# Will this change to a Trainium2 kernel pass its check?

The kernel runs 3 model parts in a row (pe, gru, lumina) on the 8 cores of one Trainium2 chip. It is written with Tile and Bass and kept as a source tree under src/, which a build step joins into one file. The check builds it, runs it in the instruction-level simulator with the race detector on, and compares the outputs with a reference. The source before the change passes.

## The change

~~~diff
--- a/src/common/banks.py
+++ b/src/common/banks.py
@@ -17,8 +17,9 @@
     ("up", (0, 1, 2, 3, 6, 7, 4, 5), "up", "up", ("mod",)),
     ("down", (0, 1, 2, 3), "down", "down", ()),
     ("rows0", (4, 7), "gru_out", "gru_out", ()),
-    ("gate_a", (0, 1), "gru", "gru", ()),
-    ("gate_b", (2, 3), "gru", "gru", ()),
+    ("gate_rx", (0, 1), "gru", "gru", ()),
+    ("gate_z", (2, 3), "gru", "gru", ()),
+    ("gate_h", (4,), "gru", "gru", ()),
     ("state", (5, 6), "down", "gru", ()),
     ("warm_gru", (7,), "gru", "gru", ()),
     ("rows1_late", (0, 1), "gru_out", "gru_out", ()),
--- a/src/gru/layer.py
+++ b/src/gru/layer.py
@@ -1,7 +1,6 @@
 from src.common import banks, tables
 from src.common.lines import Batch
 from src.gru import load, output, state, steps
-from src.gru.config import KC
 def prefetch(k):
     up = k.up_done
     for items, mark in ((load.input_weights(k), up[0]), (load.recurrent_weights(k), up[3]), (load.output_weights(k), up[5])):
@@ -15,17 +14,15 @@
     return batch
 class Entry:
     def __init__(self, k, small):
-        self.k, self.g, self.small, self.spread = k, steps.Steps(), small, None
+        self.k, self.g, self.small, self.blank = k, steps.Steps(), small, state.blank(k)
     def chunk(self, c, mark):
         if c == 0:
-            steps.first_state(self.k, self.g, self.small)
-        if c < KC:
-            self.spread = state.spread_input(self.k, c, mark)
+            state.first(self.k, self.g, self.small, self.blank)
         self.last = mark
 def run(k, entry, between=()):
     sb, g = k.sb, entry.g
-    steps.run(k, g, entry.spread, entry.last, between)
+    steps.run(k, g, entry.last, between)
     tables.use(k, tables.ATTENTION)
-    late = output.rows(k, g, 4, 2, banks.of("rows1_late")[0], [(k.dve, g.mul_n[5])], sb.g_y1[:, 1])
+    late = output.rows(k, g, 4, 2, banks.of("rows1_late")[0], [(k.dve, g.added[5])], sb.g_y1[:, 1])
     return g, late, lambda: output.rows(k, g, 0, 4, banks.of("rows1_early")[0], [(k.act, k.act.n)], sb.g_y1[:, 0])
 
--- a/src/gru/output.py
+++ b/src/gru/output.py
@@ -1,20 +1,24 @@
 from src.common.names import P
 from src.gru.config import FIRST_BLOCK, KC, SEQ
+def trail(sb, c, pair):
+    at = 64 * pair + 48
+    return sb.g_hT[:, c].rearrange("p s b -> p (s b)")[:, at : at + 32]
 def rows(k, g, first, steps, bank, free, out):
     nc, sb = k.nc, k.sb
     n, x0 = steps * SEQ, SEQ * (FIRST_BLOCK + first)
     ps = sb.bank(bank, 2)[0:n]
     for line, mark in free:
         k.pe.after(line, mark)
-    k.pe.after(k.dve, g.compact[first + steps - 1])
+    k.pe.after(k.act, g.heads[first + steps])
+    k.pe.after(k.dve, g.tails[first + steps])
     for i in range(8):
         k.stream.wait(k.pe, f"g_w_o{i}")
     marks = []
     for at, width in ((0, 512), (512, 256)):
         cols = slice(at, at + width)
         for c in range(KC):
-            lhs = sb.g_hC[:, c, first : first + steps].rearrange("p s b -> p (s b)")
-            nc.tensor.matmul(ps[:, cols], lhsT=lhs, rhs=sb.g_w_o[:, c, cols], start=(c == 0), stop=False)
+            for i in range(steps // 2):
+                nc.tensor.matmul(ps[32 * i : 32 * i + 32, cols], lhsT=trail(sb, c, first // 2 + i), rhs=sb.g_w_o[:, c, cols], start=(c == 0), stop=False)
         for c in range(at // P, (at + width) // P):
             nc.tensor.matmul(ps[:, c * P : (c + 1) * P], lhsT=sb.pe_y0[:, c, x0 : x0 + n], rhs=sb.k_ident[:, :], start=False, stop=False)
         inst = nc.tensor.matmul(ps[:, cols], lhsT=sb.k_ones[0:1, 0:n], rhs=sb.g_b_o[:, cols], start=False, stop=True)
--- a/src/gru/plan.py
+++ b/src/gru/plan.py
@@ -1,24 +1,25 @@
 from src.common.names import BF, F32, P
-from src.pe.plan import A0
+from src.pe.plan import A0, W_DN
 W0 = 4096
 G0 = A0 + 29184 + 10240
 ROWS = (
     ("g_w_in", W0, (P, 6, 2304), BF, "down", "gru"),
     ("g_w_back", W0 + 27648, (P, 6, 2304), BF, "down", "gru"),
     ("g_w_o", W0 + 55296, (P, 6, 768), BF, "down", "l_wo"),
-    ("g_h", G0, (P, 2, 192), F32, "down", "gru"),
+    ("g_h", G0, (P, 192), F32, "down", "gru"),
+    ("g_hs", G0 + 768, (P, 192), F32, "gru", "gru"),
     ("g_hb", G0 + 1536, (P, 192), BF, "down", "gru"),
-    ("g_hT", G0 + 1920, (P, 6, 7, 32), BF, "down", "gru_out"),
-    ("g_xT", G0 + 4608, (P, 6, 6, 32), BF, "down", "gru_out"),
+    ("g_hT", G0 + 1920, (P, 6, 7, 32), BF, "down", "l_wo"),
+    ("g_zh", G0 + 4608, (P, 192), F32, "gru", "gru"),
+    ("g_nu", G0 + 5376, (P, 192), F32, "gru", "gru"),
+    ("g_zhb", G0 + 6144, (P, 192), BF, "gru", "gru"),
+    ("g_nub", G0 + 6528, (P, 192), BF, "gru", "gru"),
     ("g_b_in", G0 + 6912, (1, 2304), BF, "down", "gru"),
     ("g_b_o", G0 + 11520, (1, 768), BF, "down", "l_wo"),
     ("g_r", A0 + 25856, (P, 192), F32, "gru", "gru"),
     ("g_z", A0 + 26624, (P, 192), F32, "gru", "gru"),
-    ("g_xn", A0 + 34688, (P, 2, 192), F32, "gru", "gru"),
-    ("g_u", A0 + 28160, (P, 192), F32, "gru", "gru"),
-    ("g_t", A0 + 28928, (P, 192), F32, "gru", "gru"),
-    ("g_n", A0 + 29696, (P, 192), F32, "gru", "gru"),
-    ("g_hC", A0 + 33536, (P, 6, 6, 16), BF, "gru", "l_wo"),
-    ("g_y1", A0 + 30464, (P, 2, 768), BF, "gru", "l_wo"),
+    ("g_n", A0 + 27392, (P, 192), F32, "gru", "gru"),
+    ("g_t", A0 + 28160, (P, 192), F32, "gru", "gru"),
+    ("g_y1", W_DN + 16384, (P, 2, 768), BF, "gru", "l_wo"),
 )
 
--- a/src/gru/state.py
+++ b/src/gru/state.py
@@ -1,29 +1,46 @@
 from src.common import banks
-from src.common.names import P
-from src.gru.config import EACH, FIRST_BLOCK, SEQ, STEPS
+from src.common.names import ALU, P
+from src.gru.config import EACH, GROUPS, SEQ
 BANK_A, BANK_B = banks.of("state")
-def spread_input(k, c, mark):
-    sb = k.sb
-    src = sb.pe_y0[:, c, SEQ * FIRST_BLOCK : SEQ * (FIRST_BLOCK + STEPS)].rearrange("p (s b) -> p s b", b=SEQ)
-    dst = sb.g_xT[:, c].rearrange("p s (two b) -> p s two b", two=2)
-    k.dve.after(k.dve, mark)
-    return k.dve.mark(k.nc.vector.tensor_copy(dst, src.unsqueeze(2).broadcast_to([P, STEPS, 2, SEQ])))
-def compact(k, g, s):
-    k.dve.after(k.act, g.heads[s + 1])
-    k.dve.after(k.dve, g.tails[s + 1])
-    return k.dve.mark(k.nc.vector.tensor_copy(k.sb.g_hC[:, :, s], k.sb.g_hT[:, :, s + 1, 0:SEQ]))
-def turn(k, s, ready):
+SWAP = [(i + 16) % 32 for i in range(32)]
+def columns(matrix, parity, groups=slice(0, GROUPS)):
+    return matrix.rearrange("p (j two b) -> p j two b", j=GROUPS, two=2)[:, groups, parity]
+def turn_part(k, part, matrix, parity, first, last):
     nc, sb = k.nc, k.sb
-    a, b = sb.bank_bf(BANK_A)[:, 0:P], sb.bank_bf(BANK_B)[:, 0:P]
-    for line, mark in ready:
-        k.pe.after(line, mark)
-    first = k.pe.mark(nc.tensor.transpose(a, sb.g_hb[:, 0:P], sb.k_ident[:, :]))
-    nc.tensor.transpose(b[0:64], sb.g_hb[:, P:EACH], sb.k_ident[:, :])
-    second = k.pe.mark(nc.tensor.transpose(b[64:128], sb.g_hb[:, P:EACH], sb.k_ident[:, :]))
-    k.act.after(k.pe, first)
-    head = k.act.mark(nc.scalar.copy(sb.g_hT[:, 0:4, s], a.rearrange("p (j b) -> p j b", b=32)))
-    tail = b.rearrange("p (pair odd b) -> p pair odd b", odd=2, b=32)
-    k.dve.after(k.pe, second)
-    nc.vector.tensor_copy(sb.g_hT[0:64, 4:6, s], tail[0:64, :, 0])
-    return second, head, k.dve.mark(nc.vector.tensor_copy(sb.g_hT[64:128, 4:6, s], tail[64:128, :, 1]))
+    flags = dict(start=first, stop=last, skip_group_check=True)
+    a, b = sb.bank(BANK_A)[:, 0 : GROUPS * SEQ], sb.bank(BANK_B)[:, 0 : 2 * SEQ]
+    head = k.pe.mark(nc.tensor.matmul(a, lhsT=part[:, 0:P], rhs=columns(matrix, parity), **flags))
+    for odd in range(2):
+        inst = nc.tensor.matmul(b[64 * odd : 64 * odd + 64], lhsT=part[:, P:EACH], rhs=columns(matrix, parity, slice(odd, GROUPS, 2)), **flags)
+    return head, k.pe.mark(inst)
+def keep_turned(k, g, s, marks):
+    nc, sb = k.nc, k.sb
+    at = SEQ * (s % 2)
+    dst = sb.g_hT[:, :, s, at : at + SEQ]
+    k.act.after(k.pe, marks[0])
+    g.heads[s] = k.act.mark(nc.scalar.copy(dst[:, 0:4], sb.bank(BANK_A)[:, 0 : GROUPS * SEQ].rearrange("p (j b) -> p j b", b=SEQ)))
+    k.dve.after(k.pe, marks[1])
+    g.tails[s] = k.dve.mark(nc.vector.tensor_copy(dst[:, 4:6], sb.bank(BANK_B)[:, 0 : 2 * SEQ].rearrange("p (c b) -> p c b", b=SEQ)))
+def first(k, g, small, blank):
+    small.done(k.dve)
+    small.done(k.pe)
+    g.state[-1] = k.dve.mark(k.nc.vector.tensor_copy(k.sb.g_h[:, :], k.sb.g_hb[:, :]))
+    k.act.after(k.pool, blank)
+    k.dve.after(k.pool, blank)
+    keep_turned(k, g, 0, turn_part(k, k.sb.g_hb, k.sb.k_ident, 0, True, True))
+def blank(k):
+    return k.pool.chain(k.nc.gpsimd.memset(k.sb.g_hT[:, :, :, :], 0.0))
+def turn(k, g, s, zh, new):
+    sb, parity = k.sb, (s - 1) % 2
+    k.pe.after(k.act, zh)
+    turn_part(k, sb.g_zhb, sb.k_ident, parity, True, False)
+    k.pe.after(k.dve, new)
+    keep_turned(k, g, s, turn_part(k, sb.g_nub, sb.k_minus[:, :], parity, False, True))
+def keep(k, g, s):
+    nc, sb = k.nc, k.sb
+    g.read[s] = k.dve.chain(minus_new(k, sb.g_nu[:, :]))
+    k.dve.chain(nc.vector.tensor_sub(sb.g_hs[:, :], sb.g_zh[:, :], sb.g_nu[:, :]))
+    g.state[s] = k.dve.mark(nc.vector.stream_shuffle(sb.g_h[:, :], sb.g_hs[:, :], SWAP))
+def minus_new(k, out):
+    return k.nc.vector.scalar_tensor_tensor(out=out, in0=k.sb.g_z[:, :], scalar=1.0, in1=k.sb.g_n[:, :], op0=ALU.subtract, op1=ALU.mult)
 
--- a/src/gru/steps.py
+++ b/src/gru/steps.py
@@ -2,103 +2,92 @@
 from src.common.names import ACT
 from src.common.warm import warm
 from src.gru import state
-from src.gru.config import EACH, GROUPS, KC, STEPS
-BANKS_A, BANKS_B, BANK_SPARE = banks.of("gate_a"), banks.of("gate_b"), banks.of("warm_gru")
-AHEAD = 3
-GATES = {"r": slice(0, 1), "z": slice(1, 2), "r n": slice(0, 3, 2), "z n": slice(1, 3)}
+from src.gru.config import EACH, FIRST_BLOCK, GROUPS, KC, SEQ, STEPS
+BANKS_RX, BANKS_Z, BANK_H, BANK_SPARE = banks.of("gate_rx"), banks.of("gate_z"), banks.of("gate_h"), banks.of("warm_gru")
+GATES = {"r": slice(0, 1), "z": slice(1, 2), "n": slice(2, 3), "r n": slice(0, 3, 2)}
+FILL = ((5, 1), (7, 1))
 class Steps:
     def __init__(self):
-        self.sig_z, self.mul_n, self.copied, self.turned, self.heads, self.tails = {}, {}, {}, {}, {}, {}
-        self.new, self.compact = {}, {}
-def products(k, lhs, w, gates, out, start, bias=None, chunks=range(KC)):
-    nc, cols = k.nc, GATES[gates]
+        self.heads, self.tails, self.state, self.read, self.added = {}, {}, {}, {}, {}
+def by_gate(k, lhs, rows, gates, out, start, stop):
+    cols = GATES[gates]
     n = EACH * len(range(3)[cols])
-    for c in chunks:
-        by_gate = w[:, c].rearrange("p (g n) -> p g n", g=3)
-        for j in range(GROUPS):
-            rhs = by_gate[:, cols, EACH * j : EACH * (j + 1)]
-            inst = nc.tensor.matmul(out[32 * j : 32 * j + 32, 0:n], lhsT=lhs[:, c], rhs=rhs, start=start and c == 0, stop=c == KC - 1, skip_group_check=True)
-    if bias is not None:
-        by_gate = bias.rearrange("p (g n) -> p g n", g=3)
-        for j in range(GROUPS):
-            rhs = by_gate[:, cols, EACH * j : EACH * (j + 1)]
-            inst = nc.tensor.matmul(out[32 * j : 32 * j + 32, 0:n], lhsT=k.sb.k_ones[0:1, 0:32], rhs=rhs, start=False, stop=True, skip_group_check=True)
+    gate = rows.rearrange("p (g n) -> p g n", g=3)
+    for j in range(GROUPS):
+        rhs = gate[:, cols, EACH * j : EACH * (j + 1)]
+        inst = k.nc.tensor.matmul(out[32 * j : 32 * j + 32, 0:n], lhsT=lhs, rhs=rhs, start=start, stop=stop, skip_group_check=True)
+    return inst
+def input_pieces(k, pair, gates, out, start=True):
+    sb, x0 = k.sb, SEQ * (FIRST_BLOCK + 2 * pair)
+    calls = [
+        lambda c=c: by_gate(k, sb.pe_y0[:, c, x0 : x0 + 2 * SEQ], sb.g_w_in[:, c], gates, out, start and c == 0, False)
+        for c in range(KC)
+    ]
+    return [*calls, lambda: by_gate(k, sb.k_ones[0:1, 0:32], sb.g_b_in[:, :], gates, out, False, True)]
+def pair_pieces(k, pair):
+    rx, z = k.sb.bank(BANKS_RX[pair % 2]), k.sb.bank(BANKS_Z[pair % 2])
+    return [*input_pieces(k, pair, "r n", rx), *input_pieces(k, pair, "z", z)]
+def of_state(k, s, gate, out, start):
+    for c in range(KC):
+        inst = by_gate(k, k.sb.g_hT[:, c, s], k.sb.g_w_back[:, c], gate, out, start and c == 0, c == KC - 1)
     return k.pe.mark(inst)
-def input_r(k, g, s, part):
-    sb = k.sb
-    k.pe.after(k.dve, g.mul_n.get(s - 2))
-    chunks, bias = (range(AHEAD), None) if part == 0 else (range(AHEAD, KC), sb.g_b_in[:, :])
-    products(k, sb.g_xT[:, :, s], sb.g_w_in, "r", sb.bank(BANKS_A[s % 2]), True, bias, chunks)
-def input_zn(k, g, s):
-    sb = k.sb
-    k.pe.after(k.act, g.sig_z.get(s - 2))
-    return products(k, sb.g_xT[:, :, s], sb.g_w_in, "z n", sb.bank(BANKS_B[s % 2]), True, sb.g_b_in[:, :])
-def keep_xn(k, g, s, mark):
-    sb = k.sb
-    k.act.after(k.pe, mark)
-    k.act.after(k.dve, g.new.get(s - 2))
-    g.copied[s] = k.act.mark(k.nc.scalar.copy(sb.g_xn[:, s % 2], sb.bank(BANKS_B[s % 2])[:, EACH : 2 * EACH]))
-def state_part(k, g, s):
-    sb, h = k.sb, k.sb.g_hT[:, :, s]
+def products(k, g, s):
+    sb, pair = k.sb, s // 2
+    rx, z, h = sb.bank(BANKS_RX[pair % 2]), sb.bank(BANKS_Z[pair % 2]), sb.bank(BANK_H)
     k.pe.after(k.act, g.heads[s])
     k.pe.after(k.dve, g.tails[s])
-    first = products(k, h, sb.g_w_back, "r n", sb.bank(BANKS_A[s % 2]), False)
-    k.pe.after(k.act, g.copied[s])
-    return first, products(k, h, sb.g_w_back, "z", sb.bank(BANKS_B[s % 2]), False)
+    marks = []
+    for gate, out, x_out, first in (("r", rx, rx, True), ("n", h, rx[:, EACH : 2 * EACH], False), ("z", z, z, True)):
+        if s == 0:
+            for call in input_pieces(k, 0, gate, x_out, first):
+                call()
+        if s == 0 and gate == "r":
+            for i in range(8):
+                k.stream.wait(k.pe, f"g_w_back{i}")
+        marks.append(of_state(k, s, gate, out, gate == "n" and s % 2 == 0))
+    return marks
 def gates(k, g, s, marks):
     nc, sb = k.nc, k.sb
-    a, b = sb.bank(BANKS_A[s % 2]), sb.bank(BANKS_B[s % 2])
-    old = sb.g_h[:, s % 2]
+    rx, z, h = sb.bank(BANKS_RX[s // 2 % 2]), sb.bank(BANKS_Z[s // 2 % 2]), sb.bank(BANK_H)
     k.act.after(k.pe, marks[0])
-    sig_r = k.act.mark(nc.scalar.activation(out=sb.g_r[:, :], in_=a[:, 0:EACH], func=ACT.Sigmoid))
-    k.act.after(k.pe, marks[1])
-    k.act.after(k.dve, g.new.get(s - 1))
-    g.sig_z[s] = k.act.mark(nc.scalar.activation(out=sb.g_z[:, :], in_=b[:, 0:EACH], func=ACT.Sigmoid))
+    sig_r = k.act.mark(nc.scalar.activation(out=sb.g_r[:, :], in_=rx[:, 0:EACH], func=ACT.Sigmoid))
     k.dve.after(k.act, sig_r)
-    g.mul_n[s] = k.dve.chain(nc.vector.tensor_mul(sb.g_t[:, :], sb.g_r[:, :], a[:, EACH : 2 * EACH]))
-    k.act.after(k.dve, k.dve.mark(nc.vector.tensor_add(sb.g_t[:, :], sb.g_t[:, :], sb.g_xn[:, s % 2])))
+    k.dve.after(k.pe, marks[1])
+    k.dve.chain(nc.vector.tensor_mul(sb.g_t[:, :], sb.g_r[:, :], h[:, 0:EACH]))
+    g.added[s] = k.dve.mark(nc.vector.tensor_add(sb.g_t[:, :], sb.g_t[:, :], rx[:, EACH : 2 * EACH]))
+    k.act.after(k.pe, marks[2])
+    k.act.after(k.dve, g.read.get(s - 1))
+    sig_z = k.act.mark(nc.scalar.activation(out=sb.g_z[:, :], in_=z[:, 0:EACH], func=ACT.Sigmoid))
+    k.act.after(k.dve, g.added[s])
     tanh = k.act.mark(nc.scalar.activation(out=sb.g_n[:, :], in_=sb.g_t[:, :], func=ACT.Tanh))
+    k.dve.after(k.act, sig_z)
+    k.dve.after(k.dve, g.state[s - 1])
+    k.act.after(k.dve, k.dve.mark(nc.vector.tensor_mul(sb.g_zh[:, :], sb.g_z[:, :], sb.g_h[:, :])))
+    zh = k.act.mark(nc.scalar.copy(sb.g_zhb[:, :], sb.g_zh[:, :]))
     k.dve.after(k.act, tanh)
-    k.dve.chain(nc.vector.tensor_sub(sb.g_u[:, :], old, sb.g_n[:, :]))
-    k.dve.after(k.act, g.sig_z[s])
-    k.dve.chain(nc.vector.tensor_mul(sb.g_u[:, :], sb.g_u[:, :], sb.g_z[:, :]))
-    k.dve.after(k.pe, g.turned[s])
-    return k.dve.mark(nc.vector.tensor_add(sb.g_hb[:, :], sb.g_n[:, :], sb.g_u[:, :]))
-def keep_state(k, g, s):
-    sb = k.sb
-    g.new[s] = k.dve.mark(k.nc.vector.tensor_add(sb.g_h[:, (s + 1) % 2], sb.g_n[:, :], sb.g_u[:, :]))
-    k.act.after(k.dve, g.new[s])
-    k.dve.after(k.dve, g.new[s])
-def first_state(k, g, small):
-    small.done(k.dve)
-    small.done(k.pe)
-    first = k.dve.mark(k.nc.vector.tensor_copy(k.sb.g_h[:, 0], k.sb.g_hb[:, :]))
-    g.turned[0], g.heads[0], g.tails[0] = state.turn(k, 0, [])
-    k.dve.after(k.dve, first)
-def run(k, g, spread, y_last, between):
+    return zh, k.dve.mark(state.minus_new(k, sb.g_nub[:, :]))
+def run(k, g, y_last, between):
     for i in range(2):
         k.stream.wait(k.pe, f"g_w_in{i}")
-    k.pe.after(k.dve, spread)
     k.pe.after(k.dve, y_last)
-    input_r(k, g, 0, 0)
-    input_r(k, g, 0, 1)
-    keep_xn(k, g, 0, input_zn(k, g, 0))
-    for i in range(8):
-        k.stream.wait(k.pe, f"g_w_back{i}")
+    pieces = []
     for s in range(STEPS):
-        ready = gates(k, g, s, state_part(k, g, s))
-        if s + 1 < STEPS:
-            mark = input_zn(k, g, s + 1)
-            input_r(k, g, s + 1, 0)
-        else:
-            warm(k, BANK_SPARE, 9)
+        zh, new = gates(k, g, s, products(k, g, s))
+        if s % 2 == 0 and s + 2 < STEPS:
+            pieces = pair_pieces(k, s // 2 + 1)
+        ahead, behind = FILL[s % 2]
+        for call in pieces[:ahead]:
+            call()
+        if not pieces:
+            warm(k, BANK_SPARE, 3 if s + 1 < STEPS else 5)
         if s < len(between):
             between[s]()
-        g.turned[s + 1], g.heads[s + 1], g.tails[s + 1] = state.turn(k, s + 1, [(k.dve, ready)])
-        keep_state(k, g, s)
+        state.turn(k, g, s + 1, zh, new)
+        for call in pieces[ahead : ahead + behind]:
+            call()
+        pieces = pieces[ahead + behind :]
         if s + 1 < STEPS:
-            input_r(k, g, s + 1, 1)
-            keep_xn(k, g, s + 1, mark)
-        g.compact[s] = state.compact(k, g, s)
+            state.keep(k, g, s)
+    assert not pieces
     return g
 
--- a/src/lumina/plan.py
+++ b/src/lumina/plan.py
@@ -59,7 +59,7 @@
     ("l_yn", V0 + 30464, (32, 1536), BF, "l_down", "end"),
 )
 PROJECT_USE = (
-    "k_mats", "k_eps", "v_cols", "pe_y0", "pe_y0n", "g_w_o", "g_hC", "g_b_o", "g_y1", "l_angn", "l_angx", "l_cosT", "l_sinT", "l_mod", "l_g1",
+    "k_mats", "k_eps", "v_cols", "pe_y0", "pe_y0n", "g_w_o", "g_hT", "g_b_o", "g_y1", "l_angn", "l_angx", "l_cosT", "l_sinT", "l_mod", "l_g1",
     "l_g2", "l_nall", "l_hT", "l_w_qkv", "l_sq", "l_ln", "l_rs", "l_qg", "l_t1", "l_t2", "l_qa", "l_ka", "l_va",
 )
 HEADS_USE = ("k_mats", "k_minus", "l_qa", "l_ka", "l_va", "l_m2", "l_PT", "l_lnr", "l_rl", "l_mix", "l_w_o", "l_send", "l_recv")
~~~

## Review

The change moves the GRU to paired steps, new banks, new tiles and a Pool memset of g_hT. This look lists the files under src/ to find where memory, banks, lines and marks are defined. Which files exist?

~~~text
$ wc -l src/*
    1 src/NAME
  206 src/build.py
   34 src/common/arena.py
   58 src/common/banks.py
   33 src/common/consts.py
   26 src/common/exchange.py
   29 src/common/lines.py
    7 src/common/names.py
   65 src/common/norm.py
   22 src/common/results.py
   40 src/common/rope.py
   14 src/common/sections.py
   52 src/common/softmax.py
    1 src/common/stages.py
   23 src/common/stream.py
    6 src/common/tables.py
   57 src/common/vectors.py
    4 src/common/warm.py
    5 src/gru/config.py
   30 src/gru/layer.py
   18 src/gru/load.py
   23 src/gru/output.py
   23 src/gru/plan.py
   28 src/gru/state.py
  103 src/gru/steps.py
   47 src/lumina/attention.py
   11 src/lumina/config.py
   69 src/lumina/enter.py
   19 src/lumina/layer.py
   22 src/lumina/load.py
   55 src/lumina/mlp.py
   43 src/lumina/mod.py
   42 src/lumina/output.py
   69 src/lumina/plan.py
   62 src/lumina/project.py
   29 src/lumina/reduce.py
   35 src/main.py
  102 src/pe/attention.py
   11 src/pe/config.py
   55 src/pe/first.py
   64 src/pe/layer.py
   32 src/pe/load.py
   60 src/pe/mlp.py
   42 src/pe/norm.py
   48 src/pe/output.py
   45 src/pe/plan.py
   81 src/pe/project.py
   49 src/schedule.py
 2000 total
~~~

The listing named src/common/arena.py as a file of 34 lines. This look reads it whole. How are the rows of a plan placed, and does anything check that two live tiles do not share bytes?

~~~text
$ cat -n src/common/arena.py | sed -n '1,34p'
1	from src.common.names import BF, F32, P
2	from src.common.stages import STAGES
3	FIRST, END = 16512, 229344
4	BANK = 512
5	WIDTH = {BF: 2, F32: 4}
6	def row_bytes(shape, dtype):
7	    n = WIDTH[dtype]
8	    for d in shape[1:]:
9	        n *= d
10	    return n
11	def clash(a, b):
12	    (_, at_a, shape_a, type_a, from_a, to_a), (_, at_b, shape_b, type_b, from_b, to_b) = a, b
13	    bytes_meet = at_a < at_b + row_bytes(shape_b, type_b) and at_b < at_a + row_bytes(shape_a, type_a)
14	    stage = STAGES.index
15	    return bytes_meet and stage(from_a) <= stage(to_b) and stage(from_b) <= stage(to_a)
16	class Arena:
17	    def __init__(self, nc, rows):
18	        self.rows = list(rows)
19	        for i, a in enumerate(self.rows):
20	            assert a[1] % 32 == 0 and FIRST + a[1] + row_bytes(a[2], a[3]) <= END, a
21	            for b in self.rows[:i]:
22	                assert not clash(a, b), (a, b)
23	        self._whole = {}
24	        for name, at, shape, dtype, _, _ in self.rows:
25	            self._whole[name] = nc.alloc_sbuf_tensor_at(name, list(shape), dtype, offset=FIRST + at)
26	            setattr(self, name, self._whole[name])
27	        self._psum = nc.alloc_psum_tensor("psum_banks", [P, 8 * BANK], F32)
28	    def whole(self, names):
29	        shapes = {name: shape for name, _, shape, _, _, _ in self.rows}
30	        return [*(self._whole[n][tuple(slice(None) for _ in shapes[n])] for n in names), self._psum[:, :]]
31	    def bank(self, first, count=1):
32	        return self._psum[:, first * BANK : (first + count) * BANK]
33	    def bank_bf(self, first, count=1):
34	        return self.bank(first, count).bitcast(BF)
~~~

Arena asserts on byte clashes by stage and compares stages by their index in STAGES, whose order was not yet seen. This look prints the stage list and each mention of STAGES. In what order do down, gru, gru_out and l_wo stand?

~~~text
$ grep -rnE STAGES src
src/common/stages.py:1:STAGES = ("start", "qkv", "att", "wo", "up", "down", "gru", "gru_out", "l_in", "l_qkv", "l_att", "l_wo", "l_ff", "l_down", "end")
src/common/arena.py:2:from src.common.stages import STAGES
src/common/arena.py:14:    stage = STAGES.index
src/common/banks.py:1:from src.common.stages import STAGES
src/common/banks.py:48:    stage, table = STAGES.index, {}
~~~

STAGES runs down, gru, gru_out, then l_wo far later. The clash check depends on the placement rows of every plan. This look reads src/pe/plan.py for A0, W_DN and the tiles near them. Which tiles lie where g_y1, g_hs, g_zh and g_nu now lie, and until which stage?

~~~text
$ cat -n src/pe/plan.py | sed -n '1,45p'
1	from src.common.names import BF, F32, P
2	W_QKV, W_O, W_UP, W_DN, A0 = 4096, 10240, 26624, 92160, 157696
3	X_TILES = W_DN + 45056
4	DN_HEAD = 16
5	ROWS = (
6	    ("w_qkv", W_QKV, (P, 3, 8, P), BF, "start", "qkv"),
7	    ("w_o", W_O, (P, 8, 1024), BF, "start", "wo"),
8	    ("w_up", W_UP, (P, 8, 8, 512), BF, "start", "up"),
9	    ("w_dn", W_DN, (P, DN_HEAD, 1024), BF, "start", "down"),
10	    ("w_dn_tail", W_DN + DN_HEAD * 2048, (P, 32 - DN_HEAD, 1024), BF, "att", "down"),
11	    ("pe_x", X_TILES, (P, 10, 1024), BF, "start", "qkv"),
12	    ("pe_hT", A0, (P, 8, 1280), BF, "start", "qkv"),
13	    ("pe_hn", W_DN + 32768, (P, 4, 1024), BF, "start", "qkv"),
14	    ("pe_qb", A0 + 24576, (P, 2, 512), BF, "start", "qkv"),
15	    ("pe_t1", A0 + 26624, (P, 2, 512), BF, "start", "qkv"),
16	    ("pe_t2", W_DN + 40960, (P, 2, 512), BF, "start", "qkv"),
17	    ("pe_cvb", A0 + 28672, (P, P), F32, "start", "qkv"),
18	    ("pe_qa", A0 + 29184, (P, 2, 1280), BF, "start", "att"),
19	    ("pe_ka", A0 + 34304, (P, 2, 1280), BF, "start", "att"),
20	    ("pe_va", A0 + 39424, (P, 10, 256), BF, "start", "att"),
21	    ("pe_cosT", A0 + 44544, (P, 1280), BF, "start", "qkv"),
22	    ("pe_sinT", A0 + 47104, (P, 1280), BF, "start", "qkv"),
23	    ("pe_mixall", A0 + 49664, (P, 8, 160), BF, "start", "wo"),
24	    ("v_bqkv", A0 + 53504, (1, 3, P), BF, "start", "qkv"),
25	    ("pe_angn", A0 + 52224, (P, 2, 10, 32), BF, "start", "qkv"),
26	    ("pe_angx", W_DN + 43008, (P, 8, 2, 32, 2), BF, "start", "qkv"),
27	    ("pe_PT0", A0, (P, 10, 512), BF, "att", "att"),
28	    ("pe_PT1", A0 + 10240, (P, 10, 512), BF, "att", "att"),
29	    ("pe_m2", A0 + 20480, (P, 2, 4, 2), F32, "att", "att"),
30	    ("pe_m1", A0 + 20608, (P, 2, 4), BF, "att", "att"),
31	    ("pe_ln", A0 + 20672, (P, 512), F32, "att", "att"),
32	    ("pe_rl", A0 + 22720, (P, 512), F32, "att", "att"),
33	    ("pe_mix", A0 + 24768, (P, 8, 160), BF, "att", "wo"),
34	    ("pe_xo", A0 + 44544, (P, 2, 1024), BF, "att", "att"),
35	    ("pe_xT", A0 + 52224, (P, 8, 160), BF, "att", "wo"),
36	    ("pe_x2", A0, (P, 8, 160), F32, "wo", "down"),
37	    ("pe_x2b", A0 + 5120, (P, 8, 160), BF, "wo", "wo"),
38	    ("pe_c", A0 + 7680, (P, 8, 160), F32, "wo", "wo"),
39	    ("pe_sq", A0 + 12800, (P, 8, 160), BF, "wo", "wo"),
40	    ("pe_h2", A0 + 15360, (P, 8, 160), BF, "wo", "up"),
41	    ("pe_rstd", A0 + 17920, (P, 2, 160), F32, "wo", "wo"),
42	    ("pe_hid", A0 + 29184, (P, 32, 160), BF, "up", "down"),
43	    ("pe_y0", A0 + 19200, (P, 8, 160), BF, "down", "l_in"),
44	    ("pe_y0n", A0 + 21760, (P, 2, 1024), BF, "down", "l_qkv"),
45	)
~~~

The change lets g_hT live until l_wo, so tiles of the last layer matter too. This look reads src/lumina/plan.py. Which tiles of the last layer lie over g_hT, g_y1 or the freed space of g_hC?

~~~text
$ cat -n src/lumina/plan.py | sed -n '1,69p'
1	from src.common.names import BF, F32, P
2	from src.pe.plan import A0
3	W0 = 68608
4	V0 = 4096
5	L0, L1 = A0, A0 + 29184 + 18048
6	ROWS = (
7	    ("l_w_qkv", W0, (P, 12, 576), BF, "down", "l_qkv"),
8	    ("l_w_o", W0 + 13824, (P, 2, 1536), BF, "down", "l_wo"),
9	    ("l_w_mod0", A0 + 29184, (P, 12, 640), BF, "wo", "wo"),
10	    ("l_w_mod3", A0 + 44544, (P, 12, 128), BF, "wo", "wo"),
11	    ("l_w_mod1", 4096, (P, 12, 256), BF, "att", "wo"),
12	    ("l_w_mod2", A0 + 20736, (P, 12, 128), BF, "wo", "wo"),
13	    ("l_w_gate", W0 + 47616, (P, 12, 512), BF, "gru", "l_ff"),
14	    ("l_w_up", W0 + 59904, (P, 12, 512), BF, "gru", "l_ff"),
15	    ("l_w_down", W0 + 72192, (P, 4, 1536), BF, "gru", "l_down"),
16	    ("l_silu", 3264, (P, 12), BF, "start", "wo"),
17	    ("l_modown", 3296, (P, 9), F32, "start", "gru"),
18	    ("l_mod", 3360, (P, 8, 9), F32, "start", "end"),
19	    ("l_g1", 3648, (P, 12), F32, "start", "end"),
20	    ("l_g2", 3712, (P, 12), F32, "start", "end"),
21	    ("l_th", 3776, (P, 12), F32, "start", "gru"),
22	    ("l_c0", 3872, (P, 12), F32, "start", "gru"),
23	    ("l_n", L0, (P, 768), BF, "l_in", "l_in"),
24	    ("l_nT", L0 + 1536, (P, 6, 32), BF, "l_in", "l_in"),
25	    ("l_nall", L0 + 7680, (P, 8, 6, 32), BF, "up", "l_in"),
26	    ("l_xT", L1, (P, 6, 32), BF, "l_in", "l_wo"),
27	    ("l_angx", W0 + 84480, (P, 8, 2, 32, 2), BF, "gru", "l_in"),
28	    ("l_angn", W0 + 86528, (P, 2, 2, 32), BF, "gru", "l_in"),
29	    ("l_cosT", W0 + 86784, (P, 256), BF, "gru", "l_qkv"),
30	    ("l_sinT", W0 + 87296, (P, 256), BF, "gru", "l_qkv"),
31	    ("l_recv", V0, (P, 8, 384), BF, "l_in", "l_down"),
32	    ("l_h2all", V0 + 6144, (P, 8, 12, 32), BF, "l_in", "l_ff"),
33	    ("l_hT", V0 + 12288, (P, 12, 256), BF, "l_in", "l_qkv"),
34	    ("l_sq", V0 + 18432, (P, 3, 256), BF, "l_qkv", "l_qkv"),
35	    ("l_rs", V0 + 19968, (P, 3, 256), F32, "l_qkv", "l_qkv"),
36	    ("l_ln", V0 + 23040, (P, 3, 256), F32, "l_qkv", "l_qkv"),
37	    ("l_qg", V0 + 26112, (P, 3, 256), BF, "l_qkv", "l_qkv"),
38	    ("l_t1", V0 + 27648, (P, 3, 256), BF, "l_qkv", "l_qkv"),
39	    ("l_t2", V0 + 29184, (P, 3, 256), BF, "l_qkv", "l_qkv"),
40	    ("l_qa", V0 + 30720, (P, 3, 256), BF, "l_in", "l_att"),
41	    ("l_ka", V0 + 32256, (P, 3, 256), BF, "l_in", "l_att"),
42	    ("l_va", V0 + 33792, (P, 2, 3, 128), BF, "l_in", "l_att"),
43	    ("l_PT", V0 + 35328, (P, 3, 2, 256), BF, "l_att", "l_att"),
44	    ("l_lnr", V0 + 38400, (P, 2, 256), F32, "l_att", "l_att"),
45	    ("l_rl", V0 + 40448, (P, 2, 256), F32, "l_att", "l_att"),
46	    ("l_m2", V0 + 42496, (P, 6), BF, "l_att", "l_att"),
47	    ("l_mix", V0 + 42528, (P, 2, 256), BF, "l_att", "l_wo"),
48	    ("l_send", V0 + 43552, (P, 8, 12, 32), BF, "l_wo", "l_down"),
49	    ("l_x2", V0 + 18432, (P, 12, 32), F32, "l_wo", "l_down"),
50	    ("l_x2b", V0 + 19968, (P, 12, 32), BF, "l_wo", "l_wo"),
51	    ("l_c", V0 + 20736, (P, 12, 32), F32, "l_wo", "l_wo"),
52	    ("l_sq2", V0 + 22272, (P, 12, 32), BF, "l_wo", "l_wo"),
53	    ("l_rstd", V0 + 23040, (P, 2, 32), F32, "l_wo", "l_wo"),
54	    ("l_h2", V0 + 23296, (P, 12, 32), BF, "l_wo", "l_wo"),
55	    ("l_hid", V0 + 24064, (P, 4, 256), BF, "l_ff", "l_down"),
56	    ("l_sg", V0 + 26112, (P, 2, 256), F32, "l_ff", "l_ff"),
57	    ("l_c2", V0 + 28160, (P, 12, 32), F32, "l_down", "l_down"),
58	    ("l_y", V0 + 29696, (P, 12, 32), BF, "l_down", "end"),
59	    ("l_yn", V0 + 30464, (32, 1536), BF, "l_down", "end"),
60	)
61	PROJECT_USE = (
62	    "k_mats", "k_eps", "v_cols", "pe_y0", "pe_y0n", "g_w_o", "g_hC", "g_b_o", "g_y1", "l_angn", "l_angx", "l_cosT", "l_sinT", "l_mod", "l_g1",
63	    "l_g2", "l_nall", "l_hT", "l_w_qkv", "l_sq", "l_ln", "l_rs", "l_qg", "l_t1", "l_t2", "l_qa", "l_ka", "l_va",
64	)
65	HEADS_USE = ("k_mats", "k_minus", "l_qa", "l_ka", "l_va", "l_m2", "l_PT", "l_lnr", "l_rl", "l_mix", "l_w_o", "l_send", "l_recv")
66	MIDDLE_USE = ("k_mats", "k_eps", "l_mod", "l_g2", "l_recv", "l_x2", "l_xT", "l_x2b", "l_c", "l_sq2", "l_rstd", "l_h2", "l_h2all")
67	TAIL_USE = (
68	    "k_mats", "l_mod", "l_recv", "l_x2", "l_h2all", "l_w_gate", "l_w_up", "l_w_down", "l_sg", "l_hid", "l_send", "l_c2", "l_y", "l_yn",
69	)
~~~

Hazard one is the Pool memset of g_hT against older owners of those bytes. The order of Pool before the blank memset is still open. This look reads src/pe/layer.py. Where are small_loads and Entry called, with which free marks, and what stands ahead on Pool?

~~~text
$ cat -n src/pe/layer.py | sed -n '1,64p'
1	from src.common import banks, consts, tables, vectors
2	from src.common.lines import Batch
3	from src.common.warm import warm
4	from src.gru import layer as gru_layer
5	from src.lumina import layer as lumina_layer
6	from src.lumina import load as lumina_load
7	from src.lumina import mod
8	from src.pe import attention, first, load, mlp, output, project
9	from src.pe.config import TILES
10	class Loads:
11	    def __init__(self, k):
12	        tc = k.tc
13	        self.early, self.late, self.consts, self.qkv = (Batch(tc, n) for n in ("early", "late", "consts", "qkv"))
14	        self.angles, self.own = Batch(tc, "angles"), Batch(tc, "own")
15	        self.x = [Batch(tc, f"x{t}") for t in range(TILES)]
16	def start(k):
17	    loads = Loads(k)
18	    load.x_tiles(k, loads.x)
19	    consts.load(k, loads.consts)
20	    load.projection_weights(k, loads.qkv)
21	    vectors.load_early(k, loads.early)
22	    load.angles(k, loads.angles)
23	    vectors.load_late(k, loads.late)
24	    return loads
25	def run(k):
26	    nc, sb = k.nc, k.sb
27	    loads = start(k)
28	    loads.x[TILES - 1].done(k.sp)
29	    for key, out, in_ in (*load.output_weights(k), *load.up_weights(k), *load.down_weights(k)[:4]):
30	        k.stream.push(key, out, in_)
31	    projected, s = first.run(k, loads)
32	    k.pe.after(k.act, projected.angles)
33	    k.cols = vectors.turn(k, loads.late, project.BANK_SPARE)
34	    silu = mod.condition(k, (k.pool, k.cols))
35	    attention.run(k, projected, s)
36	    k.sp.after(k.dve, projected.turns[2, 0].done)
37	    load.own_rows(k, loads.own)
38	    for key, out, in_ in (*load.down_weights(k)[4:], *lumina_load.mod_weights(k)[:1]):
39	        k.stream.push(key, out, in_)
40	    warm(k, attention.BANKS_SCORE[1], 12)
41	    mod_loads = lumina_load.mod_weights(k)
42	    k.x.arrived(k.sp, "mix2")
43	    for (key, out, in_), free in zip(mod_loads[1:3], ((k.pe, s.weighed[2, 1, 9]), (k.dve, s.divided[2, 1]))):
44	        k.stream.push(key, out, in_, [free])
45	    x_mark = output.own_transposed(k, loads.own, (s.max_ring.read[s.max_ring.count - 1],) * 2)
46	    k.stream.push(*mod_loads[3], [(k.dve, x_mark)])
47	    def idle(i):
48	        if i == 0:
49	            k.pe.after(k.dve, s.divided[2, 1])
50	            mod.columns(k, silu, (6, 7))
51	            warm(k, banks.of("warm_wo"), 4)
52	        else:
53	            k.mod = mod.columns(k, silu, (0, 1, 2, 3, 4, 5, 8))
54	            warm(k, banks.of("warm_wo"), 4)
55	    h2 = output.run(k, x_mark, s, idle)
56	    tables.use(k, tables.GELU)
57	    act, x2_mark = mlp.up(k, h2, (mod.BANK, mod.send(k, k.mod, h2)))
58	    tables.use(k, tables.GATES)
59	    for line in (k.act, k.dve):
60	        k.x.departed(line, k.x.sent)
61	    gru_layer.prefetch(k)
62	    lumina_layer.prefetch_early(k)
63	    entry = gru_layer.Entry(k, gru_layer.small_loads(k, [(k.pe, k.wo_done)]))
64	    return mlp.down(k, act, x2_mark, entry.chunk), entry
~~~

src/pe/layer.py line 63 passes the PE mark wo_done to small_loads and then builds Entry, so the blank memset is issued after small_loads. Hazard two: at step 0 the n input writes bank 0 after the r mark lets ACT read its other columns. Do the docs treat that as a conflict?

~~~text
$ grep -rnE 'same bank|bank (conflict|collision|granular)|one bank × quadrant|same PSUM bank|bank-level|whole bank|per bank' docs
(library or docs, not printed)
~~~

In docs, 02-psum.md line 206 says the race detector raises on unordered accesses of two engines to one bank and quadrant, bytes aside. This look reads lines 183 to 215. Are there exceptions?

~~~text
$ cat -n docs/trainium-docs/memories/02-psum.md | sed -n '183,215p'
(library or docs, not printed)
~~~

The old src/gru/steps.py is needed to see how bank accesses of ACT and PE were kept apart before. This look reads lines 25 to 90. Did the old step 0 order each write of a bank with the ACT and DVE reads of it?

~~~text
$ cat -n src/gru/steps.py | sed -n '25,90p'
25	            inst = nc.tensor.matmul(out[32 * j : 32 * j + 32, 0:n], lhsT=k.sb.k_ones[0:1, 0:32], rhs=rhs, start=False, stop=True, skip_group_check=True)
26	    return k.pe.mark(inst)
27	def input_r(k, g, s, part):
28	    sb = k.sb
29	    k.pe.after(k.dve, g.mul_n.get(s - 2))
30	    chunks, bias = (range(AHEAD), None) if part == 0 else (range(AHEAD, KC), sb.g_b_in[:, :])
31	    products(k, sb.g_xT[:, :, s], sb.g_w_in, "r", sb.bank(BANKS_A[s % 2]), True, bias, chunks)
32	def input_zn(k, g, s):
33	    sb = k.sb
34	    k.pe.after(k.act, g.sig_z.get(s - 2))
35	    return products(k, sb.g_xT[:, :, s], sb.g_w_in, "z n", sb.bank(BANKS_B[s % 2]), True, sb.g_b_in[:, :])
36	def keep_xn(k, g, s, mark):
37	    sb = k.sb
38	    k.act.after(k.pe, mark)
39	    k.act.after(k.dve, g.new.get(s - 2))
40	    g.copied[s] = k.act.mark(k.nc.scalar.copy(sb.g_xn[:, s % 2], sb.bank(BANKS_B[s % 2])[:, EACH : 2 * EACH]))
41	def state_part(k, g, s):
42	    sb, h = k.sb, k.sb.g_hT[:, :, s]
43	    k.pe.after(k.act, g.heads[s])
44	    k.pe.after(k.dve, g.tails[s])
45	    first = products(k, h, sb.g_w_back, "r n", sb.bank(BANKS_A[s % 2]), False)
46	    k.pe.after(k.act, g.copied[s])
47	    return first, products(k, h, sb.g_w_back, "z", sb.bank(BANKS_B[s % 2]), False)
48	def gates(k, g, s, marks):
49	    nc, sb = k.nc, k.sb
50	    a, b = sb.bank(BANKS_A[s % 2]), sb.bank(BANKS_B[s % 2])
51	    old = sb.g_h[:, s % 2]
52	    k.act.after(k.pe, marks[0])
53	    sig_r = k.act.mark(nc.scalar.activation(out=sb.g_r[:, :], in_=a[:, 0:EACH], func=ACT.Sigmoid))
54	    k.act.after(k.pe, marks[1])
55	    k.act.after(k.dve, g.new.get(s - 1))
56	    g.sig_z[s] = k.act.mark(nc.scalar.activation(out=sb.g_z[:, :], in_=b[:, 0:EACH], func=ACT.Sigmoid))
57	    k.dve.after(k.act, sig_r)
58	    g.mul_n[s] = k.dve.chain(nc.vector.tensor_mul(sb.g_t[:, :], sb.g_r[:, :], a[:, EACH : 2 * EACH]))
59	    k.act.after(k.dve, k.dve.mark(nc.vector.tensor_add(sb.g_t[:, :], sb.g_t[:, :], sb.g_xn[:, s % 2])))
60	    tanh = k.act.mark(nc.scalar.activation(out=sb.g_n[:, :], in_=sb.g_t[:, :], func=ACT.Tanh))
61	    k.dve.after(k.act, tanh)
62	    k.dve.chain(nc.vector.tensor_sub(sb.g_u[:, :], old, sb.g_n[:, :]))
63	    k.dve.after(k.act, g.sig_z[s])
64	    k.dve.chain(nc.vector.tensor_mul(sb.g_u[:, :], sb.g_u[:, :], sb.g_z[:, :]))
65	    k.dve.after(k.pe, g.turned[s])
66	    return k.dve.mark(nc.vector.tensor_add(sb.g_hb[:, :], sb.g_n[:, :], sb.g_u[:, :]))
67	def keep_state(k, g, s):
68	    sb = k.sb
69	    g.new[s] = k.dve.mark(k.nc.vector.tensor_add(sb.g_h[:, (s + 1) % 2], sb.g_n[:, :], sb.g_u[:, :]))
70	    k.act.after(k.dve, g.new[s])
71	    k.dve.after(k.dve, g.new[s])
72	def first_state(k, g, small):
73	    small.done(k.dve)
74	    small.done(k.pe)
75	    first = k.dve.mark(k.nc.vector.tensor_copy(k.sb.g_h[:, 0], k.sb.g_hb[:, :]))
76	    g.turned[0], g.heads[0], g.tails[0] = state.turn(k, 0, [])
77	    k.dve.after(k.dve, first)
78	def run(k, g, spread, y_last, between):
79	    for i in range(2):
80	        k.stream.wait(k.pe, f"g_w_in{i}")
81	    k.pe.after(k.dve, spread)
82	    k.pe.after(k.dve, y_last)
83	    input_r(k, g, 0, 0)
84	    input_r(k, g, 0, 1)
85	    keep_xn(k, g, 0, input_zn(k, g, 0))
86	    for i in range(8):
87	        k.stream.wait(k.pe, f"g_w_back{i}")
88	    for s in range(STEPS):
89	        ready = gates(k, g, s, state_part(k, g, s))
90	        if s + 1 < STEPS:
~~~

The old step 0 has all inputs issued before the first gate mark, with a wait on g.copied before z. This look searches lib for the detector. Does PsumBankConflict go by happens-before order or by simulated time?

~~~text
$ grep -rnE 'PsumBankConflict|bank_conflict|psum_bank|happens.before|vector.clock' lib/concourse
(library or docs, not printed)
~~~

lib/concourse/race_detector.pyi line 44 declares PsumBankConflict. This look reads that stub from line 1 to 80. How does it define an unordered pair on one bank?

~~~text
$ cat -n lib/concourse/race_detector.pyi | sed -n '1,80p'
(library or docs, not printed)
~~~

The stub says that two engines on one bank and quadrant with nothing ordering them conflict, reads included and bytes irrelevant. The blank memset is still open at wo_done: the second call of idle, in pe/layer.py line 53, issues mod.columns. This look reads src/lumina/mod.py. Does Pool wait for those columns in send before the memset?

~~~text
$ cat -n src/lumina/mod.py | sed -n '1,43p'
1	from src.common import banks, vectors
2	from src.common.names import ACT, P
3	from src.lumina.config import GAIN_A, GAIN_M, KC
4	BANK = banks.of("mod")
5	def vector(k, which, c=0, count=1):
6	    at = KC * which + c
7	    return k.sb.l_mod[:, :, :].rearrange("p r j -> p (r j)")[:, at : at + count]
8	def condition(k, cols):
9	    nc, sb = k.nc, k.sb
10	    cond = vectors.col(k, "lumina_cond", 0, KC)
11	    k.act.after(*cols)
12	    k.pool.after(*cols)
13	    k.pool.after(k.act, k.act.mark(nc.scalar.activation(out=sb.l_th[:, :], in_=cond, func=ACT.Tanh, scale=0.5)))
14	    k.pool.chain(nc.gpsimd.tensor_mul(sb.l_c0[:, :], sb.l_th[:, :], cond))
15	    k.pool.chain(nc.gpsimd.tensor_add(sb.l_c0[:, :], sb.l_c0[:, :], cond))
16	    return k.pool.mark(nc.gpsimd.tensor_scalar_mul(sb.l_silu[:, :], sb.l_c0[:, :], 0.5))
17	def chunk(k, j, silu):
18	    nc, sb = k.nc, k.sb
19	    w, key, at = {5: (sb.l_w_mod2, "l_mod2", 0), 6: (sb.l_w_mod1, "l_mod0", 0), 7: (sb.l_w_mod1, "l_mod0", 1), 8: (sb.l_w_mod3, "l_mod3", 0)}.get(
20	        j, (sb.l_w_mod0, "l_mod1", j)
21	    )
22	    k.pe.after(k.pool, silu)
23	    k.stream.wait(k.pe, key)
24	    for c in range(KC):
25	        inst = nc.tensor.matmul(sb.bank(BANK)[:, j : j + 1], lhsT=w[:, c, at * P : (at + 1) * P], rhs=sb.l_silu[:, c : c + 1], start=(c == 0), stop=(c == KC - 1))
26	    return inst
27	def columns(k, silu, blocks):
28	    for j in blocks:
29	        inst = chunk(k, j, silu)
30	    return k.pe.mark(inst)
31	def send(k, mark, past):
32	    for line, m in past:
33	        k.pool.after(line, m)
34	    nc, sb = k.nc, k.sb
35	    k.dve.after(k.pe, mark)
36	    k.pool.after(k.dve, read := k.dve.mark(nc.vector.tensor_add(sb.l_modown[:, :], sb.bank(BANK)[:, 0:9], vectors.col(k, "lumina_b_mod", 0, 9))))
37	    k.x.gather("mod", sb.l_mod[:, :, :], sb.l_modown[:, :])
38	    return read
39	def gains(k):
40	    nc, sb = k.nc, k.sb
41	    k.x.arrived(k.dve, "mod")
42	    nc.vector.tensor_scalar_add(sb.l_g1[:, :], vector(k, GAIN_A, 0, KC), 1.0)
43	    return k.dve.mark(nc.vector.tensor_scalar_add(sb.l_g2[:, :], vector(k, GAIN_M, 0, KC), 1.0))
~~~

src/lumina/mod.py line 36 makes Pool wait for a DVE mark that follows all columns on PE, so the memset of g_hT is ordered. The conflict on bank 0 at step 0 is left. Does the check report it?

## Verdict

1. The change pairs steps: r and n inputs share a gate_rx bank, z has banks 2 and 3, the recurrent n has bank 4, and g_hT is blanked by Pool.
2. Memory: arena.py line 22 rejects clashes as lines 11 to 15 define them. g_y1, 108544 to 111616, lies over w_dn, which ends at stage down. The memset follows the PE reads of l_w_mod0 through mod.py lines 35 and 36.
3. Main risk: at s == 0 products marks r in bank 0, then issues the n inputs into columns 192 to 384 of that bank. ACT waits only for marks[0] and reads columns 0 to 192 with the sigmoid. PE has no wait on ACT between. The old code issued all inputs first (lines 83 to 85) and waited on g.copied (line 46). The docs (02-psum.md line 206) and race_detector.pyi lines 44 to 49 make this a PsumBankConflict whatever the bytes.
4. Open: output tolerance and the stream_shuffle lowering, weighed as minor. Result: data race.

Forecast: data race.

## The check

~~~text
tile_stack_pe_gru_lumina.py: 46 modules, 1850 lines
E   concourse.bass_interp.WorkerRaceCondition: Worker process crashed during simulation: 1 (exit code 1), 2 (exit code 1), 3 (exit code 1), 4 (exit code 1), 5 (exit code 1), 6 (exit code 1), 7 (exit code 1), 8 (exit code 1)
E   Worker 1 raised bass_rust.PsumBankConflict: PSUM bank conflict (core 0): Activation READ(psum_banks) and the earlier PE WRITE(psum_banks) both use PSUM bank 0, partitions 0-31, and nothing orders them: the earlier instruction is PE instruction #1299 and engine Activation is only synchronized with PE instructions through #1294. Two engines may not access one 2048-byte PSUM bank within the same 32-partition quadrant at the same time, reads included and whether or not their bytes overlap (here partitions 0-31 on PE and 0-127 on Activation): the bank is one single-ported RAM per partition and the hardware does not arbitrate. On trn2 the NEFF runs to completion and NRT reports TRAINIUM_NC_ERROR_TYPE_PSUM_COLLISION (NRT_EXEC_COMPLETED_WITH_ERR, code 1004), a colliding read can return corrupted data and a colliding Activation or DVE write is mostly dropped; measured for every pairing of a PE write, an Activation read or write and a DVE read or write in one block, clean across quadrants and across banks. Order the two with a semaphore wait, or put them on different banks. (neuron-cc's sc
E   Prior Instruction I-2561 :  PE Matmult out=[dt.float32@psum_banks_set+192:[[4096, 32], [1, 192]]] in=[dt.bfloat16@timed_kernel/g_w_in_155_set+3840:[[13824, 128], [1, 192]], dt.bfloat16@timed_kernel/pe_y0_153_set+224:[[1280, 128], [1, 32]]] start_tensor_calc=False stop_tensor_calc=False tile_size=(128, 32) tile_position=(0, 0)  layer=timed_kernel
E   Current Instruction I-2662 : ACT Activation wait:S[line_pe]>=244 out=[dt.float32@timed_kernel/g_r_168_set:[[192, 128], [1, 192]]] in=[dt.float32@psum_banks_set:[[4096, 128], [1, 192]], 0, 1, 0] func=ActivationFunctionType.Sigmoid  update:S[line_act]++1 layer=timed_kernel
E   Prior WRITE AP: PhysicalAccessPattern(ap=[[4096, 32], [1, 192]], offset=192, dtype=dt.float32, dynamic_ap_info=None, memref='psum_banks', memsetref='psum_banks_set', shape_register=None, bass_ap=None)
E   Current READ AP: PhysicalAccessPattern(ap=[[4096, 128], [1, 192]], offset=0, dtype=dt.float32, dynamic_ap_info=None, memref='psum_banks', memsetref='psum_banks_set', shape_register=None, bass_ap=None)
E   Prior Instruction Traceback:
E     File "test_sim_stack_pe_gru_lumina.py", line 1161, in test_tile_stack_pe_gru_lumina
E       _rtest()
E     File "test_sim_stack_pe_gru_lumina.py", line 867, in test_tile_stack_pe_gru_lumina
E       _ret = tile_stack_pe_gru_lumina_kernel(tc, ins, outs)
E     File "src/main.py:35, in tile_stack_pe_gru_lumina_kernel
E       schedule__run(k)
E     File "src/schedule.py:14, in schedule__run
E       schedule__stages(k)
E     File "src/schedule.py:21, in schedule__stages
E       g, late, early = gru_layer__run(k, entry, [lambda: None, lambda: lumina_layer__prefetch_late(k)])
E     File "src/gru/layer.py:24, in gru_layer__run
E       gru_steps__run(k, g, entry.last, between)
E     File "src/gru/steps.py:75, in gru_steps__run
E       zh, new = gru_steps__gates(k, g, s, gru_steps__products(k, g, s))
E     File "src/gru/steps.py:43, in gru_steps__products
E       call()
E     File "src/gru/steps.py:23, in <lambda>
E       lambda c=c: gru_steps__by_gate(k, sb.pe_y0[:, c, x0 : x0 + 2 * gru_config__SEQ], sb.g_w_in[:, c], gates, out, start and c == 0, False)
E     File "src/gru/steps.py:18, in gru_steps__by_gate
E       inst = k.nc.tensor.matmul(out[32 * j : 32 * j + 32, 0:n], lhsT=lhs, rhs=rhs, start=start, stop=stop, skip_group_check=True)
E   Current Instruction Traceback:
E     File "test_sim_stack_pe_gru_lumina.py", line 1161, in test_tile_stack_pe_gru_lumina
E       _rtest()
E     File "test_sim_stack_pe_gru_lumina.py", line 867, in test_tile_stack_pe_gru_lumina
E       _ret = tile_stack_pe_gru_lumina_kernel(tc, ins, outs)
E     File "src/main.py:35, in tile_stack_pe_gru_lumina_kernel
E       schedule__run(k)
E     File "src/schedule.py:14, in schedule__run
E       schedule__stages(k)
E     File "src/schedule.py:21, in schedule__stages
E       g, late, early = gru_layer__run(k, entry, [lambda: None, lambda: lumina_layer__prefetch_late(k)])
E     File "src/gru/layer.py:24, in gru_layer__run
E       gru_steps__run(k, g, entry.last, between)
...
E       zh, new = gru_steps__gates(k, g, s, gru_steps__products(k, g, s))
E     File "src/gru/steps.py:53, in gru_steps__gates
E       sig_r = k.act.mark(nc.scalar.activation(out=sb.g_r[:, :], in_=rx[:, 0:gru_config__EACH], func=common_names__ACT.Sigmoid))
E   (The other workers' errors are in this exception's `raised`, and on stderr.)
1 failed
~~~

## Finding the cause

The check reported it: ACT reads bank 0 while the PE write of columns 192 to 383 at step 0 is unordered, ACT being synchronized to PE #1294 against #1299. This look reads products and gates in the changed src/gru/steps.py. Which lines set the step 0 order, exactly?

~~~text
$ cat -n src/gru/steps.py | sed -n '1,80p'
1	from src.common import banks
2	from src.common.names import ACT
3	from src.common.warm import warm
4	from src.gru import state
5	from src.gru.config import EACH, FIRST_BLOCK, GROUPS, KC, SEQ, STEPS
6	BANKS_RX, BANKS_Z, BANK_H, BANK_SPARE = banks.of("gate_rx"), banks.of("gate_z"), banks.of("gate_h"), banks.of("warm_gru")
7	GATES = {"r": slice(0, 1), "z": slice(1, 2), "n": slice(2, 3), "r n": slice(0, 3, 2)}
8	FILL = ((5, 1), (7, 1))
9	class Steps:
10	    def __init__(self):
11	        self.heads, self.tails, self.state, self.read, self.added = {}, {}, {}, {}, {}
12	def by_gate(k, lhs, rows, gates, out, start, stop):
13	    cols = GATES[gates]
14	    n = EACH * len(range(3)[cols])
15	    gate = rows.rearrange("p (g n) -> p g n", g=3)
16	    for j in range(GROUPS):
17	        rhs = gate[:, cols, EACH * j : EACH * (j + 1)]
18	        inst = k.nc.tensor.matmul(out[32 * j : 32 * j + 32, 0:n], lhsT=lhs, rhs=rhs, start=start, stop=stop, skip_group_check=True)
19	    return inst
20	def input_pieces(k, pair, gates, out, start=True):
21	    sb, x0 = k.sb, SEQ * (FIRST_BLOCK + 2 * pair)
22	    calls = [
23	        lambda c=c: by_gate(k, sb.pe_y0[:, c, x0 : x0 + 2 * SEQ], sb.g_w_in[:, c], gates, out, start and c == 0, False)
24	        for c in range(KC)
25	    ]
26	    return [*calls, lambda: by_gate(k, sb.k_ones[0:1, 0:32], sb.g_b_in[:, :], gates, out, False, True)]
27	def pair_pieces(k, pair):
28	    rx, z = k.sb.bank(BANKS_RX[pair % 2]), k.sb.bank(BANKS_Z[pair % 2])
29	    return [*input_pieces(k, pair, "r n", rx), *input_pieces(k, pair, "z", z)]
30	def of_state(k, s, gate, out, start):
31	    for c in range(KC):
32	        inst = by_gate(k, k.sb.g_hT[:, c, s], k.sb.g_w_back[:, c], gate, out, start and c == 0, c == KC - 1)
33	    return k.pe.mark(inst)
34	def products(k, g, s):
35	    sb, pair = k.sb, s // 2
36	    rx, z, h = sb.bank(BANKS_RX[pair % 2]), sb.bank(BANKS_Z[pair % 2]), sb.bank(BANK_H)
37	    k.pe.after(k.act, g.heads[s])
38	    k.pe.after(k.dve, g.tails[s])
39	    marks = []
40	    for gate, out, x_out, first in (("r", rx, rx, True), ("n", h, rx[:, EACH : 2 * EACH], False), ("z", z, z, True)):
41	        if s == 0:
42	            for call in input_pieces(k, 0, gate, x_out, first):
43	                call()
44	        if s == 0 and gate == "r":
45	            for i in range(8):
46	                k.stream.wait(k.pe, f"g_w_back{i}")
47	        marks.append(of_state(k, s, gate, out, gate == "n" and s % 2 == 0))
48	    return marks
49	def gates(k, g, s, marks):
50	    nc, sb = k.nc, k.sb
51	    rx, z, h = sb.bank(BANKS_RX[s // 2 % 2]), sb.bank(BANKS_Z[s // 2 % 2]), sb.bank(BANK_H)
52	    k.act.after(k.pe, marks[0])
53	    sig_r = k.act.mark(nc.scalar.activation(out=sb.g_r[:, :], in_=rx[:, 0:EACH], func=ACT.Sigmoid))
54	    k.dve.after(k.act, sig_r)
55	    k.dve.after(k.pe, marks[1])
56	    k.dve.chain(nc.vector.tensor_mul(sb.g_t[:, :], sb.g_r[:, :], h[:, 0:EACH]))
57	    g.added[s] = k.dve.mark(nc.vector.tensor_add(sb.g_t[:, :], sb.g_t[:, :], rx[:, EACH : 2 * EACH]))
58	    k.act.after(k.pe, marks[2])
59	    k.act.after(k.dve, g.read.get(s - 1))
60	    sig_z = k.act.mark(nc.scalar.activation(out=sb.g_z[:, :], in_=z[:, 0:EACH], func=ACT.Sigmoid))
61	    k.act.after(k.dve, g.added[s])
62	    tanh = k.act.mark(nc.scalar.activation(out=sb.g_n[:, :], in_=sb.g_t[:, :], func=ACT.Tanh))
63	    k.dve.after(k.act, sig_z)
64	    k.dve.after(k.dve, g.state[s - 1])
65	    k.act.after(k.dve, k.dve.mark(nc.vector.tensor_mul(sb.g_zh[:, :], sb.g_z[:, :], sb.g_h[:, :])))
66	    zh = k.act.mark(nc.scalar.copy(sb.g_zhb[:, :], sb.g_zh[:, :]))
67	    k.dve.after(k.act, tanh)
68	    return zh, k.dve.mark(state.minus_new(k, sb.g_nub[:, :]))
69	def run(k, g, y_last, between):
70	    for i in range(2):
71	        k.stream.wait(k.pe, f"g_w_in{i}")
72	    k.pe.after(k.dve, y_last)
73	    pieces = []
74	    for s in range(STEPS):
75	        zh, new = gates(k, g, s, products(k, g, s))
76	        if s % 2 == 0 and s + 2 < STEPS:
77	            pieces = pair_pieces(k, s // 2 + 1)
78	        ahead, behind = FILL[s % 2]
79	        for call in pieces[:ahead]:
80	            call()
~~~

Lines 40 to 47 of src/gru/steps.py showed the order at step 0: r input, r state with its mark, then n input into the same bank. The patch puts the n input ahead of that mark. Does the check then pass, or does another conflict appear?

The message names an ACT sigmoid read of PSUM bank 0, columns 0 to 191, against an earlier PE write at columns 192 to 383 from g_w_in, with ACT synchronized with PE only up to #1294 and the write at #1299. In src/gru/steps.py the loop of products, lines 40 to 47, at s == 0 issues the r input and the r state products into rx and takes marks[0], then issues the n input into rx[:, EACH : 2 * EACH]. ACT waits at line 52 for marks[0] alone, and nothing holds PE back, so both engines use bank 0 unordered. Line 40 of the change set it off by giving n its input after the r mark; pair_pieces at line 29 already issues "r n" together for later pairs.

~~~diff
--- a/src/gru/steps.py
+++ b/src/gru/steps.py
@@ -37,9 +37,9 @@
     k.pe.after(k.act, g.heads[s])
     k.pe.after(k.dve, g.tails[s])
     marks = []
-    for gate, out, x_out, first in (("r", rx, rx, True), ("n", h, rx[:, EACH : 2 * EACH], False), ("z", z, z, True)):
-        if s == 0:
-            for call in input_pieces(k, 0, gate, x_out, first):
+    for gate, out, inputs in (("r", rx, "r n"), ("n", h, None), ("z", z, "z")):
+        if s == 0 and inputs:
+            for call in input_pieces(k, 0, inputs, out):
                 call()
         if s == 0 and gate == "r":
             for i in range(8):
~~~

The n input of pair 0 now precedes marks[0] on PE, so the wait at line 52 orders the sigmoid after every step 0 write of bank 0. The conflict should be gone, and the kernel likely passes; output tolerance and the shuffle remain the open points.

~~~text
tile_stack_pe_gru_lumina.py: 46 modules, 1850 lines
Relative error of output 0 in the simulator: 2.944e-03
Relative error of output 1 in the simulator: 4.073e-03
Relative error of output 2 in the simulator: 4.520e-03
1 passed
~~~

## Why

In src/gru/steps.py, products at step 0 issued the r input and the r state products into PSUM bank 0, took marks[0] on line_pe, and then issued the n input into columns 192 to 383 of the same bank. The ACT sigmoid waited for marks[0] and read columns 0 to 191, so nothing ordered it with those later writes; the check raised PsumBankConflict, naming PE #1299 against synchronization only through #1294. The patch issued the r and n inputs together before marks[0], and the check passed. It also merged their matmuls, so that run alone does not separate order from merging, but the message names the missing order. At step 0, PE writes into the bank the r sigmoid read, issued after the mark it awaited, failed; with all step 0 writes of that bank before that mark, the kernel held.

Read before the verdict: src/common/arena.py:1-34, src/pe/plan.py:1-45, src/lumina/plan.py:1-69, src/pe/layer.py:1-64, docs/trainium-docs/memories/02-psum.md:183-215, src/gru/steps.py:25-90, lib/concourse/race_detector.pyi:1-80, src/lumina/mod.py:1-43.
